# Will this change to a Trainium2 kernel pass its check?

The kernel runs 3 model parts in a row (falcon, hunyuan, whisper) on the 8 cores of one Trainium2 chip. It is written with Tile and Bass and kept as a source tree under src/, which a build step joins into one file. The check builds it, runs it in the instruction-level simulator with the race detector on, and compares the outputs with a reference. The source before the change passes.

## The change

~~~diff
--- a/src/common/ffn.py
+++ b/src/common/ffn.py
@@ -25,6 +25,7 @@
         for r in range(8):
             nc.tensor.matmul(ps[rows, 128 * j:128 * j + 128], recv[:, r, j, :], env.consts.ident[:],
                              start=False, stop=j == count - 1 and r == 7)
+        yield pe_us(8 * 128)
     return ps[rows, :]
 def total_few(env, recv, bias, n, span, banks):
     nc, count = env.nc, recv.shape[2]
@@ -93,8 +94,8 @@
         for j in range(0, count, 4):
             k = min(4, count - j)
             c = slice(128 * (m0 + j), 128 * (m0 + j + k))
-            close(total(env, recv[:, :, j:j + k, :], self.bias[:, c], rows, sum_banks[(j // 4) % len(sum_banks)]), c)
-            yield pe_us(8 * k * 128)
+            ps = yield from total(env, recv[:, :, j:j + k, :], self.bias[:, c], rows, sum_banks[(j // 4) % len(sum_banks)])
+            close(ps, c)
 def until_sent(gen):
     for us in gen:
         if us == SENT:
--- a/src/hunyuan/self_attn.py
+++ b/src/hunyuan/self_attn.py
@@ -20,7 +20,7 @@
             for c in range(2):
                 nc.tensor.matmul(ps[:, c, 0:HALF], q[:, head, 128 * i:128 * i + 128], k[:, head, HALF * c:HALF * c + HALF], start=True, stop=True)
             nc.vector.reduce_max(low[:, i:i + 1], ps[:, :, 0:HALF], axis=AX.XY)
-            env.filler.warm(0.27)
+            env.fill(0.5)
             yield 0.4
         split_max(env, low[:], self.pad[head], M_ROW)
     def max_rows(self, head, turn_bank):
--- a/src/hunyuan/stages.py
+++ b/src/hunyuan/stages.py
@@ -75,7 +75,6 @@
         att.max_rows(1, 6)
         close(0)
         run(att.head(1, (0, 2), (4, 5)))
-        env.fill(0.5)
         close(1)
         env.filler.finish()
         flat, mix_t = mix[:].rearrange("p r h e -> p (r h e)"), env.tile("h_mixt", [128, KD, OWN], BF, self.map.exps[1].start)
~~~

## Review

The diff makes total in src/common/ffn.py a generator that yields between matmul groups accumulating in one PSUM tile. What do lines 1 to 75 show about total, its bank and any other caller?

~~~text
$ cat -n src/common/ffn.py | sed -n '1,75p'
1	from contextlib import nullcontext
2	from src.common.order import pe_us
3	from src.common.types import ACTF, BF, F32
4	from src.common.vectors import add_row
5	SENT = 0.0
6	PAUSE = 1e3
7	def up(env, weight, kd, h, cores, m, hid, bias, bank):
8	    nc, t = env.nc, h.shape[3]
9	    n = cores.stop - cores.start
10	    ps = env.bank("up_ps", [128, n, t], F32, bank)
11	    for k in range(kd):
12	        nc.tensor.matmul(ps[:], weight(k), h[:, cores, k, :], start=k == 0, stop=k == kd - 1)
13	    last = nc.scalar.activation(hid[:, m, :], ps[:].rearrange("p r t -> p (r t)"), ACTF.Gelu_apprx_tanh, bias=bias)
14	    return pe_us(kd * n * t), last
15	def down(env, weight, mh, hid, bank):
16	    ps = env.bank("dn_ps", [128, hid.shape[2]], F32, bank)
17	    for m in range(mh):
18	        env.nc.tensor.matmul(ps[:], weight(m), hid[:, m, :], start=m == 0, stop=m == mh - 1)
19	    return ps
20	def total(env, recv, bias, rows, bank):
21	    nc, count, n = env.nc, recv.shape[2], rows.stop - rows.start
22	    ps = env.bank("sum_ps", [128, 128 * count], F32, bank)
23	    add_row(env, ps[rows, :], bias, n)
24	    for j in range(count):
25	        for r in range(8):
26	            nc.tensor.matmul(ps[rows, 128 * j:128 * j + 128], recv[:, r, j, :], env.consts.ident[:],
27	                             start=False, stop=j == count - 1 and r == 7)
28	    return ps[rows, :]
29	def total_few(env, recv, bias, n, span, banks):
30	    nc, count = env.nc, recv.shape[2]
31	    ps = env.bank("few_ps", [128, count, n], F32, banks[0])
32	    for r in range(8):
33	        nc.tensor.matmul(ps[:], env.consts.ident[:], recv[:, r, :, :], start=r == 0, stop=r == 7)
34	    sums = env.tile("few_sums", [128, count, n], F32, span)
35	    nc.vector.tensor_copy(sums[:], ps[:])
36	    blocks = []
37	    for i, j0 in enumerate(range(0, count, 4)):
38	        k = min(4, count - j0)
39	        out = env.bank("few_out", [n, 128 * k], F32, banks[i])
40	        add_row(env, out[:], bias[:, 128 * j0:128 * (j0 + k)], n)
41	        for j in range(k):
42	            nc.tensor.matmul(out[:, 128 * j:128 * j + 128], sums[:, j0 + j, :], env.consts.ident32[:], start=False, stop=j == k - 1)
43	        blocks.append(out[:])
44	    return blocks
45	class Sums:
46	    def __init__(self, env, weight, mh, bias, send_at, recv_at):
47	        self.env, self.weight, self.mh, self.bias = env, weight, mh, bias
48	        self.send_at, self.recv_at, self.n = send_at, recv_at, 0
49	        self.few = None
50	        self.dense = ()
51	    def pipelined(self, pieces, m0, count, send, banks):
52	        env, groups = self.env, [(j, piece) for j in range(count) for piece in pieces]
53	        def steps(i):
54	            j, (hid, _, _) = groups[i]
55	            c = slice(128 * (m0 + j), 128 * (m0 + j) + 128)
56	            return [(self.weight(m, c), hid[:, m, :]) for m in range(self.mh)]
57	        def out(i, ps):
58	            return ps[:, 0:groups[i][1][0].shape[2]]
59	        def evacuate(i, ps):
60	            j, (_, place, view) = groups[i]
61	            return env.evac.copy(place(send, j), view(out(i, ps)), only=engine(i))
62	        def engine(i):
63	            return ("act", "dve")[(i // len(pieces) + i) % 2]
64	        wide = max(hid.shape[2] for hid, _, _ in pieces)
65	        env.pipeline.run("dn_ps", len(groups), [128, wide], banks, steps, evacuate, self.dense, [send], engine, out)
66	    def run(self, pieces, m0, count, rows, close, banks, sum_banks, stream=None, early=False):
67	        env, t, n = self.env, rows.stop - rows.start, 0
68	        send = env.tile("send", [128, 8, count, t], BF, self.send_at[self.n % len(self.send_at)])
69	        recv = env.tile("recv", [128, 8, count, t], BF, self.recv_at[self.n % len(self.recv_at)])
70	        flat = "p r j t -> p r (j t)"
71	        to = recv[:].rearrange(flat)
72	        self.n += 1
73	        with env.exchange.open(to, stream=stream) if early else nullcontext() as ex:
74	            if self.dense:
75	                self.pipelined(pieces, m0, count, send, banks)
~~~

total allocates sum_ps in the bank its caller gives, then accumulates 8 matmuls per j. Lines 1 to 75 show no caller of total. How do the rest of Sums.run and until_sent treat the yields?

~~~text
$ cat -n src/common/ffn.py | sed -n '76,150p'
76	            for j in range(0 if self.dense else count):
77	                c = slice(128 * (m0 + j), 128 * (m0 + j) + 128)
78	                for hid, place, view in pieces:
79	                    ps = down(env, lambda m: self.weight(m, c), self.mh, hid, banks[n % len(banks)])
80	                    n += 1
81	                    env.evac.copy(place(send, j), view(ps[:]))
82	                    yield pe_us(self.mh * hid.shape[2])
83	            if early:
84	                ex.all_to_all(send[:].rearrange(flat))
85	        if not early:
86	            env.exchange.all_to_all(to, send[:].rearrange(flat), stream=stream)
87	        yield SENT
88	        if t < 32 and count > 8:
89	            for i, ps in enumerate(total_few(env, recv, self.bias, t, self.few, sum_banks)):
90	                close(ps, slice(128 * (m0 + 4 * i), 128 * (m0 + min(count, 4 * i + 4))))
91	            yield 3.0
92	            return
93	        for j in range(0, count, 4):
94	            k = min(4, count - j)
95	            c = slice(128 * (m0 + j), 128 * (m0 + j + k))
96	            close(total(env, recv[:, :, j:j + k, :], self.bias[:, c], rows, sum_banks[(j // 4) % len(sum_banks)]), c)
97	            yield pe_us(8 * k * 128)
98	def until_sent(gen):
99	    for us in gen:
100	        if us == SENT:
101	            return
102	        yield us
103	def lagged(gens, lag, before_last=None, done=lambda i: None, pause=False):
104	    waiting = []
105	    for i, gen in enumerate(gens):
106	        yield from until_sent(gen)
107	        waiting.append((i, gen))
108	        if len(waiting) > lag:
109	            first, gen = waiting.pop(0)
110	            yield from gen
111	            done(first)
112	    for i, gen in waiting:
113	        if before_last and i == len(gens) - 1:
114	            before_last()
115	        if pause and i == len(gens) - 1:
116	            yield PAUSE
117	        yield from gen
118	        done(i)
~~~

The diff turns total into a generator and uses env.fill in place of filler.warm. Where over the whole of src are total, until_sent, Sums, fill, warm and finish called or defined?

~~~text
$ grep -rnE '\btotal\(|import .*\btotal\b|until_sent|Sums\(|\.fill\(|def fill|\.warm\(|def warm|filler|Filler|sums\.run' src
src/hunyuan/stages.py:51:                env.fill(3.0)
src/hunyuan/stages.py:55:                env.fill(2.0)
src/hunyuan/stages.py:57:        env.filler.finish()
src/hunyuan/stages.py:78:        env.fill(0.5)
src/hunyuan/stages.py:80:        env.filler.finish()
src/hunyuan/stages.py:83:        env.filler.warm(4.5)
src/hunyuan/stages.py:97:        env.filler.add(whisper.before((6, 7)))
src/hunyuan/stages.py:109:            env.filler.warm(1.0)
src/hunyuan/stages.py:116:        env.fill(2.0)
src/hunyuan/stages.py:121:            env.fill(1.5)
src/hunyuan/close.py:2:from src.common.ffn import until_sent
src/hunyuan/close.py:23:        env.fill(5.0)
src/hunyuan/close.py:43:        env.fill(6.0)
src/hunyuan/close.py:46:        run(until_sent(down))
src/hunyuan/close.py:47:        env.fill(4.5)
src/hunyuan/self_attn.py:23:            env.filler.warm(0.27)
src/hunyuan/ffn.py:36:        sums = ffn.Sums(env, lambda m, c: env.stream.take(f"h_wdn{m // 2 * 2}")[:, m % 2, c], MH, bias, send_at, recv_at)
src/hunyuan/ffn.py:43:        gens = [sums.run(self.pieces, m0, count, slice(0, n), close, banks, sum_banks, stream, early) for m0, count in chunks]
src/whisper/stages.py:53:        env.filler.finish()
src/whisper/stages.py:55:        env.filler.add(more)
src/whisper/stages.py:63:        env.fill(0.5)
src/whisper/stages.py:67:        env.fill(7.0)
src/whisper/stages.py:75:        env.fill(1.0)
src/whisper/stages.py:77:        env.fill(1.0)
src/whisper/stages.py:82:        env.fill(12.0)
src/whisper/cross.py:18:            env.fill(1.0)
src/whisper/cross.py:26:    env.fill(1.0)
src/whisper/ffn.py:19:    env.fill(1.0)
src/schedule.py:24:        env.exchange, env.evac, env.filler = Exchange(env), Evac(env), Fill(env)
src/schedule.py:34:    env.filler.add(hunyuan.before(sbuf_map.hall.again(), (6, 7)))
src/schedule.py:38:        env.filler.finish()
src/schedule.py:45:    env.fill(11.0)
src/schedule.py:47:    env.filler.add(falcon.close())
src/schedule.py:56:        env.filler.finish()
src/common/order.py:22:    def fill(self, us):
src/common/order.py:29:        self.warm(us)
src/common/order.py:30:    def warm(self, us):
src/common/consts.py:4:def fill(engine, tile, value):
src/common/env.py:5:        self.consts = self.stream = self.exchange = self.evac = self.filler = self.pipeline = None
src/common/env.py:6:    def fill(self, us):
(54 lines in all)
~~~

Sums.run now yields after each j inside total, before close reads sum_ps; src/schedule.py:47 adds falcon.close() to the filler, and src/common/order.py:22 defines fill. What do fill and warm run, and how do add and finish handle a generator?

~~~text
$ cat -n src/common/order.py | sed -n '1,75p'
1	from collections import deque
2	from concourse import mybir
3	from src.common.types import F32
4	WARM_US, WARM_BANK = 0.133, 7
5	def run(gen):
6	    for _ in gen:
7	        pass
8	def merge(main, other, ahead=0):
9	    gens = [other] * ahead + [main]
10	    for g in gens:
11	        next(g, None)
12	    live = [main, other]
13	    while live:
14	        for g in list(live):
15	            if next(g, live) is live:
16	                live.remove(g)
17	class Fill:
18	    def __init__(self, env):
19	        self.env, self.queue = env, deque()
20	    def add(self, gen):
21	        self.queue.append(gen)
22	    def fill(self, us):
23	        while self.queue and us > 0:
24	            took = next(self.queue[0], None)
25	            if took is None:
26	                self.queue.popleft()
27	            else:
28	                us -= took
29	        self.warm(us)
30	    def warm(self, us):
31	        n = int(us / WARM_US)
32	        if n > 0:
33	            ps, zeros = self.env.bank("warm_ps", [128, 256], F32, WARM_BANK), self.env.consts.idle
34	            for _ in range(n):
35	                self.env.nc.tensor.matmul(ps[:], zeros[:, 0:128], zeros, start=True, stop=True)
36	    def finish(self, count=None):
37	        for _ in range(len(self.queue) if count is None else count):
38	            run(self.queue.popleft())
39	def behind(env, inst, other):
40	    env.tc.add_manual_dep(getattr(inst, "ins", inst), other.ins.name, mybir.DependencyInfo(mybir.DependencyClass.Sync, mybir.DependencyReason.DATA), reason="order")
41	def pe_us(columns):
42	    return columns / 1950.0
~~~

src/schedule.py:47 adds falcon.close() to the filler before later work. What order do lines 15 to 65 give between that add, the hunyuan stages and each finish?

~~~text
$ cat -n src/schedule.py | sed -n '15,65p'
15	from src.sbuf_map import SbufMap
16	from src.whisper import plan as whisper_plan
17	from src.whisper.config import D as WD, T as WT
18	from src.whisper.stages import Whisper
19	def run(tc, ins, outs):
20	    pools = tc.sbuf_pool(name="sbuf", bufs=1), tc.psum_pool(name="psum", bufs=1)
21	    with pools[0] as sbuf, pools[1] as psum, tc.manual_schedule(engines={ENG.SP, ENG.PE, ENG.Pool}):
22	        env, sbuf_map = Env(tc, ins, outs, Arena(sbuf, psum)), SbufMap()
23	        env.consts = Consts(env, sbuf_map.const)
24	        env.exchange, env.evac, env.filler = Exchange(env), Evac(env), Fill(env)
25	        env.stream, env.pipeline = Stream(env, sbuf_map.ring), Pipeline(env)
26	        ffn = falcon_plan.ffn_loads(ins)
27	        env.stream.plan(falcon_plan.qkv_loads(ins) + falcon_plan.out_loads(ins) + ffn[:3] + ffn[4:-1])
28	        env.stream.plan(hunyuan_plan.loads(ins) + whisper_plan.loads(ins))
29	        layers(env, sbuf_map)
30	def layers(env, sbuf_map):
31	    falcon, hunyuan, whisper = Falcon(env, sbuf_map), Hunyuan(env, sbuf_map), Whisper(env, sbuf_map)
32	    falcon.projections()
33	    falcon.attention(hunyuan.fetch)
34	    env.filler.add(hunyuan.before(sbuf_map.hall.again(), (6, 7)))
35	    falcon.output()
36	    falcon.send()
37	    def send_before():
38	        env.filler.finish()
39	        hunyuan.send_before()
40	    falcon.up({1: send_before, 3: lambda: hunyuan.modulation(6)})
41	    hunyuan.make_room()
42	    falcon.down_first(sbuf_map.hand.again())
43	    whisper.fetch_vectors()
44	    hunyuan.attention_input(falcon.y[0:OWN, 0:D])
45	    env.fill(11.0)
46	    hunyuan.projections(falcon.sum_columns)
47	    env.filler.add(falcon.close())
48	    hunyuan.attention(whisper)
49	    hunyuan.cross_attention()
50	    whisper.fetch_rows()
51	    hunyuan.norm3()
52	    x_at = sbuf_map.hand.start + D * 2
53	    x = env.tile("w_x", [WT, WD], BF, x_at)
54	    more = hunyuan.feed_next(x[:])
55	    def close():
56	        env.filler.finish()
57	        hunyuan.store()
58	    whisper.run(x, x_at, more, falcon.store, close)
~~~

The last hunk removes env.fill(0.5) at src/hunyuan/stages.py:78, between head 1 and close(1). Which tiles, banks and filler calls surround the self attention in lines 35 to 100?

~~~text
$ cat -n src/hunyuan/stages.py | sed -n '35,100p'
35	        self.mix_at = span
36	        fill(env.nc.gpsimd, self.q[64:128, :, :], 0)
37	        fill(env.nc.gpsimd, self.k[64:128, :, :], 0)
38	        fill(env.nc.gpsimd, self.k[M_ROW:M_ROW + 2, :, :], 1)
39	        env.nc.gpsimd.memset(self.v[:, :, :, E:V_W], 1.0)
40	    def projections(self, between):
41	        env, q, k, v = self.env, self.q, self.k, self.v
42	        self.mix = env.tile("h_mix", [OWN, 8, MINE, E], BF, self.mix_at)
43	        project = qkv.Project(env, self.h, self.rows[0], (self.gain["qn"], self.gain["kn"]), q, k, v, self.map.exps)
44	        ps = project.multiply(0, (0, 1, 2, 3), 4)
45	        for pair in range(qkv.PAIRS):
46	            n = project.norm(pair, ps)
47	            if pair + 1 < qkv.PAIRS:
48	                ps = project.multiply(pair + 1, (0, 1, 2, 3), 4)
49	            else:
50	                env.stream.done("h_wqkv")
51	                env.fill(3.0)
52	            if pair == 0:
53	                between()
54	            else:
55	                env.fill(2.0)
56	            project.turn(pair, n, (5, 6))
57	        env.filler.finish()
58	        self.att = SelfAttention(env, q, k, v, self.map.pads.again(), self.map.exps)
59	    def attention(self, whisper):
60	        env, nc, att, mix, span = self.env, self.env.nc, self.att, self.mix, self.map.late_x.again()
61	        self.x1, self.xb_at = env.tile("h_x1", [OWN, D], F32, span), span.take(D * 2)
62	        self.xb = env.tile("h_xb", [OWN, D], BF, self.xb_at)
63	        b_cq, b_co = (row(env, f"h_b{n}", env.ins[f"hunyuan_b_{n}"], span) for n in ("cq", "co"))
64	        self.late_rows = b_cq, b_co, row(env, "h_bdown", env.ins["hunyuan_b_down"], self.map.b_down.again())
65	        def close(head):
66	            with env.exchange.open(mix[:, :, head, :]) as ex:
67	                run(att.pending)
68	                ex.all_to_all(att.rows[:, :, head, :])
69	        run(att.row_max(0, (0, 2)))
70	        second = att.row_max(1, (0,))
71	        for _ in range(3):
72	            next(second)
73	        att.max_rows(0, 6)
74	        merge(att.head(0, (2,), (4, 5)), second)
75	        att.max_rows(1, 6)
76	        close(0)
77	        run(att.head(1, (0, 2), (4, 5)))
78	        env.fill(0.5)
79	        close(1)
80	        env.filler.finish()
81	        flat, mix_t = mix[:].rearrange("p r h e -> p (r h e)"), env.tile("h_mixt", [128, KD, OWN], BF, self.map.exps[1].start)
82	        temp = env.tile("h_gated", [OWN, D], F32, self.map.exps[0].start)
83	        env.filler.warm(4.5)
84	        for i, (k0, count) in enumerate(((0, 4), (4, 4), (8, 3))):
85	            turn_all(env, mix_t[:, k0:k0 + count, :], flat[:, 128 * k0:], OWN, 128, count, (4 + i % 2,))
86	        def take(n, ps):
87	            at, width = BLOCKS3[n]
88	            c = slice(at, at + width)
89	            nc.vector.tensor_tensor(temp[:, c], ps, self.gates[0][:, c], ALU.mult)
90	            nc.vector.tensor_tensor(self.xb[:, c], temp[:, c], self.x[:, c], ALU.add)
91	            nc.gpsimd.tensor_tensor(self.x1[:, c], temp[:, c], self.x[:, c], ALU.add)
92	        names = [f"h_wo{k}" for k in range(KD)]
93	        cross.output(env, mix_t, lambda k: env.stream.take(names[k])[:, 0, :], self.rows[1], names, take, (0, 1, 2), f"h_wcq{KD - 1}")
94	        whisper.make_room()
95	        whisper.fetch()
96	        env.stream.pump()
97	        env.filler.add(whisper.before((6, 7)))
98	    def cross_attention(self):
99	        env, nc = self.env, self.env.nc
100	        span = self.map.cross.again()
~~~

The queue holds falcon.close() in hunyuan.attention until the finish at src/hunyuan/stages.py:80, and a fill before it draws one step or more. Which lines of src/falcon/stages.py define close and down_first, and which call sums?

~~~text
$ grep -rnE 'def |sum_banks|sums|send_at|recv_at|total|banks' src/falcon/stages.py
18:    def __init__(self, env, sbuf_map):
21:    def projections(self):
36:        def statistics(g):
39:        def normalize(g):
43:        def turn(g):
78:    def attention(self, before_mix):
90:        def close(head):
109:    def output(self):
119:    def send(self):
137:    def up(self, between):
143:    def down_first(self, hand_over):
152:    def later_products(self):
155:    def sum_columns(self):
156:        run(self.later.sums(slice(0, 2)))
157:    def close(self):
159:        yield from self.later.sums(slice(2, 4))
162:    def store(self):
~~~

src/hunyuan/self_attn.py is in the diff. Which banks do row_max, max_rows, head and pending allocate and where do they yield, so that a filler step can fall between a matmul and its reader?

~~~text
$ cat -n src/hunyuan/self_attn.py | sed -n '1,75p'
1	from src.common.softmax import max_rows, split_max, weigh
2	from src.common.types import ACTF, AX, BF, F32
3	from src.hunyuan.config import E, M_ROW, MINE, OWN, T, TILES
4	HALF = T // 2
5	class SelfAttention:
6	    def __init__(self, env, q, k, v, span, exps):
7	        self.env, self.q, self.k, self.v = env, q, k, v
8	        self.low = [env.tile("h_low", [128, TILES], F32, span) for _ in range(MINE)]
9	        self.inv = [env.tile("h_inv", [OWN, 8], F32, span) for _ in range(MINE)]
10	        self.pad = [env.tile("h_pad", [128, TILES, M_ROW + 2], BF, span) for _ in range(MINE)]
11	        self.rows = env.tile("h_rows", [OWN, 8, MINE, E], BF, span)
12	        self.p_at = [span.start for span in exps]
13	        for t in self.pad:
14	            env.nc.gpsimd.memset(t[:], 0.0)
15	    def row_max(self, head, bank_pairs):
16	        env, nc, q, k = self.env, self.env.nc, self.q, self.k
17	        low = self.low[head]
18	        for i in range(TILES):
19	            ps = env.bank("h_s_ps", [128, 2, 512], F32, bank_pairs[i % len(bank_pairs)])
20	            for c in range(2):
21	                nc.tensor.matmul(ps[:, c, 0:HALF], q[:, head, 128 * i:128 * i + 128], k[:, head, HALF * c:HALF * c + HALF], start=True, stop=True)
22	            nc.vector.reduce_max(low[:, i:i + 1], ps[:, :, 0:HALF], axis=AX.XY)
23	            env.filler.warm(0.27)
24	            yield 0.4
25	        split_max(env, low[:], self.pad[head], M_ROW)
26	    def max_rows(self, head, turn_bank):
27	        for c in range(2):
28	            max_rows(self.env, self.pad[head], slice(3 * c, 3 * c + 3), M_ROW, self.q[M_ROW:M_ROW + 2, head, HALF * c:HALF * c + HALF], turn_bank)
29	    def head(self, head, bank_pairs, out_banks):
30	        env, nc, q, k, v = self.env, self.env.nc, self.q, self.k, self.v
31	        p = env.tile("h_p", [128, TILES, T], BF, self.p_at[head % 2])
32	        for j in range(TILES):
33	            ps = env.bank("h_st_ps", [128, 2, 512], F32, bank_pairs[j % len(bank_pairs)])
34	            for c in range(2):
35	                nc.tensor.matmul(ps[:, c, 0:HALF], k[:, head, 128 * j:128 * j + 128], q[:, head, HALF * c:HALF * c + HALF], start=True, stop=True)
36	            nc.scalar.activation(p[:, j, :].rearrange("p (c t) -> p c t", c=2), ps[:, :, 0:HALF], ACTF.Exp)
37	            yield 0.4
38	        def sums():
39	            for c in range(2):
40	                owners = slice(4 * c, 4 * c + 4)
41	                yield from weigh(env, lambda r: [(j, p[:, j, OWN * r:OWN * r + OWN]) for j in range(TILES)],
42	                                 lambda j: v[:, j, head, 0:E + 1], owners, E, self.rows[:, owners, head, :], self.inv[head][:, owners], out_banks[c])
43	        self.pending = sums()
~~~

Row_max(0) takes two banks per step from 0 and 2, reads them before its yield, and, after the change, fills between. The grep put the close generator at src/falcon/stages.py:157 with later.sums(slice(2, 4)). What banks and tiles do lines 119 to 180 use, and where does close yield?

~~~text
$ cat -n src/falcon/stages.py | sed -n '119,180p'
119	    def send(self):
120	        env = self.env
121	        span = self.plan.rest.again()
122	        self.hid_x = env.tile("f_hidx", [128, MH, 512], BF, span)
123	        self.hid_y = env.tile("f_hidy", [128, MH, 256], BF, span)
124	        self.hid_b = env.tile("f_hidb", [128, MH, 256], BF, span)
125	        self.slots = span.again_from()
126	        self.alls = [env.tile("f_h2all", [128, 8, KD, PIECE], BF, span) for _ in range(4)]
127	        mine = Span(self.plan.rest.start + 70912, 4096)
128	        self.norm.send(0, self.alls[0], mine, 4)
129	        env.stream.hold(self.alls[0][:])
130	        env.stream.done(*[f"f_wo1{r}" for r in range(8)], last=f"f_wup{KD - 8}")
131	        for q in range(1, 4):
132	            self.norm.send(q, self.alls[q], mine, 4 + q % 2)
133	        env.stream.hold(self.alls[3][:])
134	        env.stream.side(self.last_down, self.plan.rest.start + 62464)
135	        env.stream.pump()
136	        env.fill(3.5)
137	    def up(self, between):
138	        env = self.env
139	        for q, (hid, first) in enumerate(((self.hid_x, 0), (self.hid_x, 256), (self.hid_y, 0), (self.hid_b, 0))):
140	            between.get(q, lambda: None)()
141	            ffn.up(env, (self.cols_tile, self.cols["b_up"]), self.alls[q], hid, first, (0, 1, 2, 3))
142	        env.stream.done(*[f"f_wup{k}" for k in range(0, KD - 4, 4)])
143	    def down_first(self, hand_over):
144	        env = self.env
145	        self.y = env.tile("f_y", [128, D], BF, hand_over)
146	        at = [self.slots.take(ffn.SLOT) for _ in range(ffn.SENDS + ffn.RECVS)]
147	        self.down = ffn.Down(env, self.b_down, self.x1, self.y, self.hid_x, self.hid_y, self.hid_b, at[:ffn.SENDS], at[ffn.SENDS:])
148	        first = self.down.first((0, 1, 2, 3), (4, 5))
149	        self.later = self.down.later((6, 7), (6, 7))
150	        env.filler.add(self.later_products())
151	        run(first)
152	    def later_products(self):
153	        yield from self.later.products()
154	        self.env.stream.done(*[f"f_wdn{m}" for m in range(0, MH - 2, 2)])
155	    def sum_columns(self):
156	        run(self.later.sums(slice(0, 2)))
157	    def close(self):
158	        env = self.env
159	        yield from self.later.sums(slice(2, 4))
160	        self.every = env.nc.dram_tensor("falcon_every", [8, 128, D], BF, addr_space="Shared")
161	        env.exchange.gather(self.every[:, :, :], self.y[:], "R p f -> S R p f", "late")
162	    def store(self):
163	        for block in BLOCKS:
164	            dst, src = rows_in_order(self.env.outs[0], self.every, *block, slice(0, D))
165	            self.env.nc.sync.dma_start(out=dst, in_=src)
~~~

src/falcon/stages.py:156 and 159 call self.later.sums. Which files hold its class and every caller of total?

~~~text
$ grep -rnE '\btotal\(|import.*\btotal|def sums|later_products|Later|LATER|sum_columns|def bank|sum_banks' src
src/hunyuan/cross.py:48:    def sums(self, g, turn_bank, out_bank):
src/hunyuan/self_attn.py:38:        def sums():
src/hunyuan/ffn.py:31:    def down(self, bias, chunks, recvs, span, banks, sum_banks, stream=None, early=False, done=lambda i: None):
src/hunyuan/ffn.py:43:        gens = [sums.run(self.pieces, m0, count, slice(0, n), close, banks, sum_banks, stream, early) for m0, count in chunks]
src/schedule.py:46:    hunyuan.projections(falcon.sum_columns)
src/common/arena.py:31:    def bank(self, name, shape, dtype, bank):
src/common/ffn.py:20:def total(env, recv, bias, rows, bank):
src/common/ffn.py:66:    def run(self, pieces, m0, count, rows, close, banks, sum_banks, stream=None, early=False):
src/common/ffn.py:89:            for i, ps in enumerate(total_few(env, recv, self.bias, t, self.few, sum_banks)):
src/common/ffn.py:96:            close(total(env, recv[:, :, j:j + k, :], self.bias[:, c], rows, sum_banks[(j // 4) % len(sum_banks)]), c)
src/falcon/stages.py:150:        env.filler.add(self.later_products())
src/falcon/stages.py:152:    def later_products(self):
src/falcon/stages.py:155:    def sum_columns(self):
src/falcon/ffn.py:7:LATER = ((NEXT_M, 3), (NEXT_M + 3, 2))
src/falcon/ffn.py:39:        gens = [self.run(self.next, m0, count, slice(0, OWN2), *how) for m0, count in LATER]
src/falcon/ffn.py:41:        return Later(gens)
src/falcon/ffn.py:42:class Later:
src/falcon/ffn.py:48:    def sums(self, which):
src/falcon/attend.py:18:        def sums(half):
~~~

src/falcon/stages.py:149 gives both bank sets as (6, 7), and att.max_rows at src/hunyuan/stages.py:73 takes bank 6. How many columns and generators make sums(slice(2, 4)) at src/falcon/ffn.py:48, how are yields shaped, and what does their close read?

~~~text
$ cat -n src/falcon/ffn.py | sed -n '1,60p'
1	from src.common import ffn
2	from src.common.ffn import lagged, until_sent
3	from src.common.owners import OWN2, REST
4	from src.common.types import ACTF, ALU
5	from src.falcon.config import KD, MH, NEXT_M, PIECE
6	FIRST = ((0, 3), (3, 3), (6, 3), (9, 2))
7	LATER = ((NEXT_M, 3), (NEXT_M + 3, 2))
8	SLOT, SENDS, RECVS = 3 * OWN2 * 8 * 2, 4, 4
9	def up(env, cols, h, hid_tile, first, banks):
10	    weights = [env.stream.take(f"f_wup{k}") for k in range(0, KD, 4)]
11	    tile, bias = cols
12	    hid = hid_tile[:, :, first:first + 8 * PIECE]
13	    def steps(m):
14	        return [(weights[k // 4][:, k % 4, 128 * m:128 * m + 128], h[:, :, k, :]) for k in range(KD)]
15	    def gelu(m, ps):
16	        return env.nc.scalar.activation(hid[:, m, :], ps[:].rearrange("p r t -> p (r t)"), ACTF.Gelu_apprx_tanh, bias=bias[:, m:m + 1])
17	    env.pipeline.run("f_up_ps", MH, [128, 8, PIECE], banks, steps, gelu, [h, *weights], [hid_tile, tile])
18	def piece(hid, at, q):
19	    return (hid, lambda send, j: send[:, :, j, at:at + PIECE * q].rearrange("p r (q t) -> p q r t", q=q),
20	            lambda ps: ps.rearrange("p (q r t) -> p q r t", q=q, t=PIECE))
21	class Down:
22	    def __init__(self, env, b_down, x1, y, hid_x, hid_y, hid_b, send_at, recv_at):
23	        self.env, self.x1, self.y = env, x1, y
24	        self.sums = ffn.Sums(env, lambda m, c: env.stream.take(f"f_wdn{m // 2 * 2}")[:, m % 2, c], MH, b_down, send_at, recv_at)
25	        self.reads = [hid_x, hid_y] + [env.stream.take(f"f_wdn{m}") for m in range(0, MH, 2)]
26	        self.next, self.rest = [piece(hid_x, 0, 2), piece(hid_y, 2 * PIECE, 1)], [piece(hid_b, 0, 1)]
27	    def run(self, pieces, m0, count, rows, *how, early=False):
28	        def close(ps, c):
29	            self.env.nc.vector.tensor_tensor(self.y[rows, c], ps, self.x1[rows, c], ALU.add)
30	        return self.sums.run(pieces, m0, count, rows, close, *how, early=early)
31	    def first(self, *how):
32	        self.sums.dense = self.reads
33	        gens = [self.run(self.next, m0, count, slice(0, OWN2), *how, early=True) for m0, count in FIRST]
34	        def before_last():
35	            self.sums.dense = ()
36	            self.env.fill(7.0)
37	        yield from lagged(gens, 2, before_last)
38	    def later(self, *how):
39	        gens = [self.run(self.next, m0, count, slice(0, OWN2), *how) for m0, count in LATER]
40	        gens += [self.run(self.rest, m0, 8, slice(OWN2, OWN2 + REST), *how) for m0 in (0, 8)]
41	        return Later(gens)
42	class Later:
43	    def __init__(self, gens):
44	        self.gens = gens
45	    def products(self):
46	        for gen in self.gens:
47	            yield from until_sent(gen)
48	    def sums(self, which):
49	        for gen in self.gens[which]:
50	            yield from gen
~~~

src/common/arena.py:31 defines bank, through which both max_rows and total may allocate in bank 6. How are the old tile and its later accesses treated there?

~~~text
$ cat -n src/common/arena.py | sed -n '1,60p'
1	from math import prod
2	from src.common.types import size_of
3	ALIGN = 32
4	BANK = 2048
5	def bytes_of(shape, dtype):
6	    return prod(shape[1:]) * size_of(dtype)
7	class Span:
8	    def __init__(self, start, size, name="span"):
9	        self.start, self.end, self.at, self.name = start, start + size, start, name
10	    def take(self, size):
11	        at = self.at
12	        self.at += -(-size // ALIGN) * ALIGN
13	        assert self.at <= self.end, f"{self.name}: {self.at - self.end} bytes too many"
14	        return at
15	    def sub(self, size, name=None):
16	        return Span(self.take(size), size, name or self.name)
17	    def again(self):
18	        return Span(self.start, self.end - self.start, self.name)
19	    def again_from(self):
20	        return Span(self.at, self.end - self.at, self.name)
21	    @property
22	    def left(self):
23	        return self.end - self.at
24	class Arena:
25	    def __init__(self, sbuf, psum):
26	        self.sbuf, self.psum = sbuf, psum
27	    def tile(self, name, shape, dtype, at):
28	        if isinstance(at, Span):
29	            at = at.take(bytes_of(shape, dtype))
30	        return self.sbuf.tile(list(shape), dtype, name=name, offset=at)
31	    def bank(self, name, shape, dtype, bank):
32	        return self.psum.tile(list(shape), dtype, name=name, offset=bank * BANK)
~~~

Arena.bank at src/common/arena.py:31-32 places each tile at bank * 2048 in PSUM and keeps no record of live tiles itself. Line 40 of src/falcon/ffn.py gives two generators of count 8, which take banks 6 and 7 from src/falcon/stages.py:149. The verdict asks what happens when att.max_rows takes bank 6 while a sum_ps there is not yet closed.

## Verdict

1. The change makes total yield after each 128-column group, before close reads sum_ps, and makes row_max draw from the filler (env.fill at src/hunyuan/self_attn.py:23).
2. Before, src/common/ffn.py:96 allocated, summed and closed without a yield, so no other bank user fell inside a sum.
3. Now a step costs 1024 / 1950 = 0.525, above 0.5, so src/common/order.py:23-28 takes one step per fill and issues no warm matmul on bank 7. Env.fill likely forwards to it.
4. falcon.close runs sums(slice(2, 4)): two generators of count 8, each four groups in bank 6, then four in bank 7. Steps 1-4 use bank 6, 5-8 bank 7; step 9 closes that and opens bank 6 again.
5. TILES is likely 6 (the slices at self_attn.py:28 cover 0 to 6). row_max(0) gives 6 fills, and three next(second) give 3 more: 9 in all.
6. att.max_rows(0, 6) at src/hunyuan/stages.py:73 then likely allocates bank 6, its turn_bank, with sum_ps at one group of four. The remaining matmuls follow in merge (steps 10 to 12), and close in the finish at line 80.
7. PE is manually ordered (src/schedule.py:21). The new tile likely waits for release of sum_ps, whose last accesses stand behind it: a cycle. The body of max_rows and the pool's release rule were not read; a bad read is the open alternative.
8. The fill removed at src/hunyuan/stages.py:78 is followed by finish at line 80, which still drains the queue.

Forecast: deadlock.

## The check

~~~text
tile_stack_falcon_hunyuan_whisper.py: 49 modules, 2124 lines
E   concourse.bass_interp.DeadlockException: Deadlock detected!
E   Tile h_wcq8_4690 (needed by I-7783, InstRemoteWaitInc from src/common/stream.py:45) is waiting for a slot of tag 'offset=38400 bytes=2816 bufs=1 align_bytes=32' of pool 'sbuf' (bufs=1); live tiles on the bytes of that tag's free slots: h_wo0_3041.
E   Tile max_ps_4363 (needed by I-4364, InstMatmult from src/common/softmax.py:11) is waiting for a slot of tag 'offset=12288 bytes=2048 bufs=1 align_bytes=32' of pool 'psum' (bufs=1); all of that tag's slots are held by sum_ps_4353.
E   If the tiles on a line above must be live at the same time, raise bufs= for their tag or give some of them another tag.
E   If tiles on the same bytes must be live at the same time, give one of them other bytes, for example with offset= or a larger ring window.
Core 0 deadlocked waiting for tile slot h_wcq8_4690 (space=SB, bytes=360448, tag=Some("offset=38400 bytes=2816 bufs=1 align_bytes=32_sbuf_95")) in I-7783
Core 0 deadlocked waiting for tile slot max_ps_4363 (space=PSUM, bytes=262144, tag=Some("offset=12288 bytes=2048 bufs=1 align_bytes=32_psum_98")) in I-4364
(cores stuck: [0]; every core's waits and its program are in check.log)
1 failed
~~~

## Finding the cause

The check refused the build: max_ps at src/common/softmax.py:11 waits for bank 6 (offset 12288), held by sum_ps. What do max_rows, split_max and weigh do with their banks, and does any of them call the filler?

~~~text
$ cat -n src/common/softmax.py | sed -n '1,60p'
1	from src.common.types import ALU, F32
2	def split_max(env, low, pad, at):
3	    nc = env.nc
4	    nc.vector.tensor_scalar(pad[:, :, at], low, -1.0, None, ALU.mult)
5	    nc.vector.scalar_tensor_tensor(pad[:, :, at + 1], low, -1.0, pad[:, :, at], ALU.mult, ALU.subtract)
6	def max_rows(env, pad, tiles, at, dst, bank):
7	    nc = env.nc
8	    p, n = pad.shape[0], tiles.stop - tiles.start
9	    ps = env.bank("max_ps", [128, n, p], F32, bank)
10	    for i in range(n):
11	        nc.tensor.matmul(ps[0:at + 2, i, :], pad[:, tiles.start + i, 0:at + 2], env.consts.ident[0:p, 0:p], start=True, stop=True)
12	    nc.scalar.copy(dst, ps[at:at + 2, :, :].rearrange("p n t -> p (n t)"))
13	def weigh(env, weights, values, tiles, width, rows, inv, bank):
14	    nc, p = env.nc, rows.shape[0]
15	    n = tiles.stop - tiles.start
16	    out = env.bank("weigh_ps", [p, n, width + 2], F32, bank)
17	    for i in range(n):
18	        steps = [(w, values(j)) for j, w in weights(tiles.start + i)]
19	        for s, (w, v) in enumerate(steps):
20	            nc.tensor.matmul(out[:, i, 0:width + 1], w, v, start=s == 0, stop=s == len(steps) - 1)
21	        yield 0.04 * len(steps)
22	    nc.vector.reciprocal(inv, out[:, :, width])
23	    nc.vector.tensor_tensor(rows, out[:, :, 0:width], inv.unsqueeze(2).broadcast_to([p, n, width]), ALU.mult)
~~~

Fill.fill at src/common/order.py:22 takes the steps, while row_max calls env.fill at src/common/env.py:6. Does Env.fill do more than forward to it?

~~~text
$ cat -n src/common/env.py | sed -n '1,12p'
1	class Env:
2	    def __init__(self, tc, ins, outs, arena):
3	        self.tc, self.nc, self.ins, self.outs, self.arena = tc, tc.nc, ins, outs, arena
4	        self.tile, self.bank = arena.tile, arena.bank
5	        self.consts = self.stream = self.exchange = self.evac = self.filler = self.pipeline = None
6	    def fill(self, us):
7	        self.filler.fill(us)
~~~

The counting of nine steps before max_rows(0, 6) rests on TILES, imported from src/hunyuan/config.py. What value do that constant and its neighbours T and M_ROW have?

~~~text
$ grep -rnE 'TILES|^T\b|OWN|M_ROW|REST' src/hunyuan/config.py
1:from src.common.owners import OWN2
2:T, D, HID = 768, 1408, 6144
3:OWN, TILES = OWN2, 6
15:M_ROW = 96
~~~

The message also names h_wcq8 at src/common/stream.py:45, waiting for the bytes of h_wo0. What does check.log list as waiting on I-4364, max_ps_4363, sum_ps_4353 or h_wo0_3041?

~~~text
$ grep -rnE '(max_ps_4363|sum_ps_4353|h_wo0_3041|I-4364\b)' check.log
2:Core 0, ins I-4365, InstMatmult from src/common/softmax.py:11 deadlocked waiting for instruction I-4364, InstMatmult from src/common/softmax.py:11 to start in instruction I-4365
3:Core 0, ins I-4366, InstMatmult from src/common/softmax.py:11 deadlocked waiting for instruction I-4364, InstMatmult from src/common/softmax.py:11 to start in instruction I-4366
6:Core 0, ins I-4367, InstTensorCopy from src/common/softmax.py:12 deadlocked waiting for instruction I-4364, InstMatmult from src/common/softmax.py:11 to complete in instruction I-4367
8:Core 0, ins I-4369, InstMatmult from src/common/softmax.py:11 deadlocked waiting for instruction I-4364, InstMatmult from src/common/softmax.py:11 to start in instruction I-4369
11:Core 0, ins I-4370, InstMatmult from src/common/softmax.py:11 deadlocked waiting for instruction I-4364, InstMatmult from src/common/softmax.py:11 to start in instruction I-4370
14:Core 0, ins I-4371, InstMatmult from src/common/softmax.py:11 deadlocked waiting for instruction I-4364, InstMatmult from src/common/softmax.py:11 to start in instruction I-4371
18:Core 0, ins I-4372, InstTensorCopy from src/common/softmax.py:12 deadlocked waiting for instruction I-4364, InstMatmult from src/common/softmax.py:11 to start in instruction I-4372
10986:Core 0, ins I-7377, BassTilePoolBoundary (release boundary of pool psum) from src/schedule.py:21 deadlocked waiting for instruction I-4364, InstMatmult from src/common/softmax.py:11 to complete in instruction I-7377
13097:Core 0, ins I-7378, BassTilePoolBoundary (release boundary of pool sbuf) from src/schedule.py:21 deadlocked waiting for instruction I-4364, InstMatmult from src/common/softmax.py:11 to complete in instruction I-7378
15396:Core 0, ins I-7939, BassTileRelease from test_sim_stack_falcon_hunyuan_whisper.py::865 deadlocked waiting for instruction I-4364, InstMatmult from src/common/softmax.py:11 to complete in instruction I-7939
15974:Core 0, ins I-8480, BassTileRelease from test_sim_stack_falcon_hunyuan_whisper.py::865 deadlocked waiting for instruction I-4364, InstMatmult from src/common/softmax.py:11 to complete in instruction I-8480
16035:Core 0, ins I-8500, BassTileRelease from test_sim_stack_falcon_hunyuan_whisper.py::865 deadlocked waiting for instruction I-4364, InstMatmult from src/common/softmax.py:11 to complete in instruction I-8500
20011:Core 0 deadlocked waiting for tile slot max_ps_4363 (space=PSUM, bytes=262144, tag=Some("offset=12288 bytes=2048 bufs=1 align_bytes=32_psum_98")) in instruction I-4364
21076:I-3044:  SP DMACopy out=[sym_ap(h_wo0_3041)] in=[sym_ap(hunyuan_w_o)] queue=qSPDynamicHW mode=Copy oob_is_err=True cce_op=AluOpType.bypass single_packet=False ant_dge_precooked=True  update:S[load3]+=16 layer=timed_kernel
[cut]
~~~

Softmax.py:9 allocates max_ps in the bank given, no line of it calls the filler, and env.fill only forwards. TILES is 6. check.log shows I-4364 waiting for that slot, which the message says sum_ps holds. Does the kernel pass once both max_rows calls use bank 5?

The build names max_ps_4363 (src/common/softmax.py:11), which waits for PSUM offset 12288, bank 6, held by sum_ps_4353. The new env.fill(0.5) at src/hunyuan/self_attn.py:23 takes one filler step per tile, and a step is now 1024 / 1950 = 0.525. Six tiles of row_max(0) and three next(second) make nine steps. Each rest generator of 8 columns has four groups in bank 6 and four in bank 7, so step 9 closes the first and opens bank 6 for the second with one group of four issued. att.max_rows(0, 6) at src/hunyuan/stages.py:73 then allocates bank 6 ahead of the other three groups, which are written later on the manually ordered PE, and ahead of close, a vector instruction, while its slot needs them. The yield inside total, together with that fill, set it off; h_wcq8 is likely a consequence.

~~~diff
--- a/src/hunyuan/stages.py
+++ b/src/hunyuan/stages.py
@@ -70,9 +70,9 @@
         second = att.row_max(1, (0,))
         for _ in range(3):
             next(second)
-        att.max_rows(0, 6)
+        att.max_rows(0, 5)
         merge(att.head(0, (2,), (4, 5)), second)
-        att.max_rows(1, 6)
+        att.max_rows(1, 5)
         close(0)
         run(att.head(1, (0, 2), (4, 5)))
         close(1)
~~~

The build should schedule and the check should pass. Bank 5 is free at both calls: row_max and head 0 take banks 0 to 3, falcon sums take 6 and 7, and head 0's weigh allocates banks 4 and 5 only when close(0) runs, after both calls.

~~~text
tile_stack_falcon_hunyuan_whisper.py: 49 modules, 2124 lines
Relative error of output 0 in the simulator: 4.584e-03
Relative error of output 1 in the simulator: 4.956e-03
Relative error of output 2 in the simulator: 6.627e-03
1 passed
~~~

The fix was run again with one part left out at a time (lines of the changed kernel):
- src/hunyuan/stages.py:73: needed; without it: E   concourse.bass_interp.DeadlockException: Deadlock detected!
- src/hunyuan/stages.py:75: not needed, the check passes without it.

What is left of the fix, which passes:

~~~diff
--- a/src/hunyuan/stages.py
+++ b/src/hunyuan/stages.py
@@ -70,7 +70,7 @@
         second = att.row_max(1, (0,))
         for _ in range(3):
             next(second)
-        att.max_rows(0, 6)
+        att.max_rows(0, 5)
         merge(att.head(0, (2,), (4, 5)), second)
         att.max_rows(1, 6)
         close(0)
~~~

## Why

With the `yield` inside `total` and `env.fill(0.5)` in `row_max`, nine filler steps precede `att.max_rows(0, 6)` at `src/hunyuan/stages.py:73`. By count, the ninth leaves `sum_ps` in bank 6 with one of four groups issued. `max_ps` waits for that slot, while the other matmuls of `sum_ps` are written later on manually ordered PE: the build deadlocks. Moving line 73 alone to bank 5 passes; moving line 75 alone deadlocks. No run removes only the `yield` or only the fill.

At line 75, by count, all four groups are issued and only the vector read in `close` remains, on an engine not listed in `manual_schedule`.

In these runs, max_ps allocated in bank 6 between the matmuls of one sum_ps there deadlocked; with no max_ps allocated in bank 6 while sum_ps matmuls were outstanding there, the build passed.

Read before the verdict: src/common/ffn.py:1-75, src/common/ffn.py:76-150, src/common/order.py:1-75, src/schedule.py:15-65, src/hunyuan/stages.py:35-100, src/hunyuan/self_attn.py:1-75, src/falcon/stages.py:119-180, src/falcon/ffn.py:1-60, src/common/arena.py:1-60.
